# Will this change to a Trainium2 kernel pass its check?

The kernel runs 3 model parts in a row (bitnet, griffin, tinyllama) on the 8 cores of one Trainium2 chip. It is written with Tile and Bass and kept as a source tree under src/, which a build step joins into one file. The check builds it, runs it in the instruction-level simulator with the race detector on, and compares the outputs with a reference. The source before the change passes.

## The change

~~~diff
--- a/src/common/stream.py
+++ b/src/common/stream.py
@@ -1,6 +1,7 @@
 from concourse import bass
 from src.common.lines import Line, section
-RING = 8
+RING, DEPTH = 8, 2
+PARCEL = 32768
 SHARE = 16384
 THIN = 4096
 def near_far(f, t, src, view, cols=slice(None), out=slice(None)):
@@ -17,20 +18,23 @@
         self.turn = 0
         self.fine = False
     def issue(self, s, loads, after=None, engine=None, share=SHARE):
-        landed = []
-        engine = engine or self.f.nc.sync
+        flight, engine = [], engine or self.f.nc.sync
         if after and loads:
             engine.wait_ge(after[0].sem, after[1])
         for tensor, parts in loads:
-            line = self.ring[self.turn % RING]
-            self.turn += 1
-            if line.at:
-                engine.wait_ge(line.sem, line.at)
-            for out, src in (piece for part in parts for piece in self.pieces(*part, share)):
-                line.up(engine.dma_start(out=out, in_=src), 16)
-            s.finish(line, line.at, tensor)
-            landed.append((line, line.at))
-        return landed
+            pieces = [piece for part in parts for piece in self.pieces(*part, share)]
+            count = PARCEL // share if self.fine and len(parts[0][0].shape) == 3 else len(pieces)
+            for k in range(0, len(pieces), count):
+                line = self.ring[self.turn % RING]
+                self.turn += 1
+                if line.at:
+                    engine.wait_ge(line.sem, line.at)
+                if self.fine and len(flight) == DEPTH:
+                    engine.wait_ge(*flight.pop(0))
+                for out, src in pieces[k : k + count]:
+                    line.up(engine.dma_start(out=out, in_=src), 16)
+                flight.append((line.sem, line.at))
+                s.finish(line, line.at, tensor)
     def pieces(self, out, src, share):
         if not self.fine or len(out.shape) != 3 or out.shape[0] < 64:
             return [(out, src)]
--- a/src/schedule.py
+++ b/src/schedule.py
@@ -34,7 +34,7 @@
     f.vectors = f.place("vector", vectors.PLAN)
     with f.tc.manual_schedule(engines=ORDERED):
         bitnet(f, m, b, w, g, gw, e)
-        returned = griffin(f, b, g, gw, e, t, tw)
+        returned = griffin(f, b, g, gw, e, t, tw, griffin_loads.hidden(f, gw))
         tinyllama(f, e, t, tw, *returned)
 def bitnet(f, m, b, w, g, gw, e):
     hidden, lower = bitnet_loads.gate_weights(f, w), bitnet_loads.down_weights(f, w)
@@ -83,6 +83,7 @@
         wire.hops(pieces, STAGGERED)
         prepare.run(f, g)
         warm.wait(f, "hid", 8)
+        f.stream.load("behind_hid", griffin_loads.hidden(f, gw)[:2], behind=[b.remG])
         down.run(f, b, w, g)
         halves(wire, (g.xG0, g.xG1), (g.z0, g.z1), "s0 s1 r0 r1 h0 h1 q0 q1", rows=((g.stats0, g.row0), (g.stats1, g.row1)))
         down.run_rest(f, b, w)
@@ -101,21 +102,20 @@
     pieces = [Piece(landing, source[:]) for landing, source in zip(landings, sources)]
     pieces += [Piece(landing, row[:1, :], place=lambda t, r: t[r % 4 : r % 4 + 1]) for landing, row in rows]
     wire.hops(pieces, [("shrq".index(step[0]) % 2 + 1, int(step[1]) + 2 * (step[0] in "rq")) for step in order.split()], **home)
-def griffin(f, b, g, w, e, t, tw):
+def griffin(f, b, g, w, e, t, tw, hidden):
     k, _ = tiny_loads.past(f, e)
-    hidden = griffin_loads.hidden(f, w)
     with gather(f, spreads=[g.uG0, g.uG1]) as wire:
-        f.stream.load("behind_x0", griffin_loads.out(f, w) + hidden[:1], behind=g.xG1, share=THIN)
+        f.stream.load("behind_x0", griffin_loads.out(f, w) + hidden[2:3], behind=g.xG1)
         branches.run(f, g, w)
         halves(wire, (g.uG0, g.uG1), (g.u0, g.u1), "s0 h0 s1 h1")
         warm.wait(f, "u", 8, bank=1)
     with gather(f, spreads=[g.mG0, g.mG1, g.zG0, g.zG1, g.stats0, g.stats1], hops=2) as wire:
-        f.stream.load("behind_u", hidden[1:3], behind=g.uG1, share=THIN)
+        f.stream.load("behind_u", hidden[3:] + griffin_loads.down(f, w)[:1], behind=g.uG1)
         gates.run(f, g, w)
         halves(wire, (g.mG0, g.mG1), (g.m0, g.m1), "s0 h0 s1 h1")
         f.ids.read(f.nc.scalar)
         warm.wait(f, "m", 12)
-        f.stream.load("behind_m", hidden[3:], behind=g.mG1, share=THIN)
+        f.stream.load("behind_m", griffin_loads.down(f, w)[1:], behind=g.mG1, share=THIN)
         griffin_mix_out.run(f, g, w, b.y, 0)
         griffin_mix_out.run(f, g, w, b.y, 1)
         halves(wire, (g.zG0, g.zG1), (g.zz0, g.zz1), "s0 h0 s1 h1 r0 r1 q0 q1", rows=((g.stats0, g.row0), (g.stats1, g.row1)))
@@ -123,13 +123,13 @@
     own, last = f.place("griffin_back", griffin_back.PLAN), griffin_back.landing(f)
     hidG = (g.hidG10, g.hidG11, g.hidG00, g.hidG01)
     with gather(f, spreads=[*hidG, t.xG, e.stats], hops=2) as wire:
-        f.stream.load("behind_z1", [k] + griffin_loads.down(f, w) + tiny_loads.queries(f, tw)[:1], behind=g.zG1[:1])
+        f.stream.load("behind_z1", [k] + tiny_loads.queries(f, tw), behind=g.zG1[:1])
         griffin_gate_up.run(f, g, w)
         pieces = [Piece(landing, hid[:]) for landing, hid in zip(hidG, (g.hid10, g.hid11, g.hid00, g.hid01))]
         wire.hops(pieces, ((1, 0), (1, 1), (2, 0), (2, 1), (1, 2), (2, 2), (1, 3), (2, 3)))
         tiny_prepare.rotation(f, t)
         tiny_prepare.turn_keys(f, e, (0, 1, 2, 3), (1, 2, 3, 0))
-        late = tiny_loads.keys_values(f, tw) + tiny_loads.queries(f, tw)[1:] + tiny_loads.past(f, e)[1:]
+        late = tiny_loads.keys_values(f, tw) + tiny_loads.past(f, e)[1:]
         f.stream.load("behind_hid2", late, behind=[g.hidG11[0]])
         griffin_down.second(f, g, w, e)
         exchange(wire, (t.xG,), (e.z,), row=(e.stats, e.row))
~~~

## Review

The diff rewrites issue in src/common/stream.py, adding the flight list, DEPTH and PARCEL, and it removes the returned landed list. What do the rest of the stream class, pieces, load and the callers of issue inside this file look like, and does any of them use the returned list?

~~~text
$ cat -n src/common/stream.py | sed -n '1,70p'
1	from concourse import bass
2	from src.common.lines import Line, section
3	RING = 8
4	SHARE = 16384
5	THIN = 4096
6	def near_far(f, t, src, view, cols=slice(None), out=slice(None)):
7	    half, parts = src.shape[0] // 2, []
8	    for other in (False, True):
9	        rows = src[bass.ds(f.ids.die(f.nc.sync, other) * half, half), cols]
10	        n = t.shape[1] // 2
11	        parts.append((t[:, n * other : n * (other + 1), out], view(rows)))
12	    return (t, parts)
13	class Stream:
14	    def __init__(self, f):
15	        self.f = f
16	        self.ring = [Line(f.tc, f"load{i}") for i in range(RING)]
17	        self.turn = 0
18	        self.fine = False
19	    def issue(self, s, loads, after=None, engine=None, share=SHARE):
20	        landed = []
21	        engine = engine or self.f.nc.sync
22	        if after and loads:
23	            engine.wait_ge(after[0].sem, after[1])
24	        for tensor, parts in loads:
25	            line = self.ring[self.turn % RING]
26	            self.turn += 1
27	            if line.at:
28	                engine.wait_ge(line.sem, line.at)
29	            for out, src in (piece for part in parts for piece in self.pieces(*part, share)):
30	                line.up(engine.dma_start(out=out, in_=src), 16)
31	            s.finish(line, line.at, tensor)
32	            landed.append((line, line.at))
33	        return landed
34	    def pieces(self, out, src, share):
35	        if not self.fine or len(out.shape) != 3 or out.shape[0] < 64:
36	            return [(out, src)]
37	        rows = out.shape[1]
38	        count = min(rows, max(1, round(rows * (out.shape[0] // 16 * out.shape[2] * 2) / share)))
39	        spans = [slice(rows * k // count, rows * (k + 1) // count) for k in range(count)]
40	        return [(out[:, span], src[:, span]) for span in spans]
41	    def load(self, name, loads, engine=None, behind=(), share=SHARE):
42	        with section(self.f, name) as s:
43	            if behind:
44	                sp = self.f.nc.sync
45	                sp.keepalive_nop([sp.lower_ap(t[:]) for t in behind])
46	            self.issue(s, loads, engine=engine, share=share)
47	            if behind:
48	                s.finish(self.ring[(self.turn - 1) % RING], self.ring[(self.turn - 1) % RING].at, *behind)
~~~

Inside stream.py lines 1-48 load ignores the value returned by issue; callers elsewhere are still to be searched. The new issue calls s.finish once per parcel, so several times for one tensor and with different ring lines. From the import at line 2: what do Line.up and section.finish do with a repeated tensor, and is each earlier line kept?

~~~text
$ cat -n src/common/lines.py | sed -n '1,60p'
1	from contextlib import contextmanager
2	class Line:
3	    def __init__(self, tc, name):
4	        self.sem, self.at = tc.alloc_semaphore(name), 0
5	    def up(self, inst, by=1):
6	        inst.then_inc(self.sem, by)
7	        self.at += by
8	        return self.at
9	class Section:
10	    def __init__(self):
11	        self.done = {}
12	    def finish(self, line, value, *tensors):
13	        self.done.setdefault((line.sem, value), []).extend(t[:] for t in tensors)
14	@contextmanager
15	def section(f, name):
16	    lines = f.engines + f.stream.ring
17	    for line in lines:
18	        line.at = 0
19	    s = Section()
20	    with f.tc.tile_critical(name=name, done=s.done):
21	        yield s
22	        for line in lines:
23	            if line.at:
24	                s.done.setdefault((line.sem, line.at), [])
~~~

Section.finish at lines.py 12-13 keeps all pairs of semaphore and value, each with its list of tensors, and section resets line.at to 0 at lines 17-18. The changed issue thus names one tensor under several pairs. Where does tile_critical take the done map, and does it keep several pairs for one tensor?

~~~text
$ grep -rnE 'tile_critical|\bdone\b' lib/concourse
(library or docs, not printed)
~~~

The grep pointed to lib/concourse/tile_rust.pyi line 849, where tile_critical is declared with the type of done. What does the text there say of one tensor under several semaphore and value pairs?

~~~text
$ cat -n lib/concourse/tile_rust.pyi | sed -n '846,912p'
(library or docs, not printed)
~~~

The stub at tile_rust.pyi 849-855 shows done as a map from semaphore and value to a list of access patterns and says nothing of a tensor that stands under several pairs. From the same name tile_critical: which page of docs explains done?

~~~text
$ grep -rnE 'done=|\bdone\b.*(semaphore|tensor|tile|critical)|critical.*done' docs
(library or docs, not printed)
~~~

The page is 02-tile.md; by its line 147, a tile listed under more than one key of done counts as finished once each of those keys has been reached, and the values are relative to the start of the section. Repeated finish calls therefore keep every parcel. What do lines 135-165 require of the sections, and can an entry wait now block behind the new waits?

~~~text
$ cat -n docs/trainium-docs/programming-models/02-tile.md | sed -n '135,166p'
(library or docs, not printed)
~~~

For the diff itself: which lines of src/ use issue, load, fine and the returned list, and which lines name the load functions moved between sections (hidden, down, queries)?

~~~text
$ grep -rnE '\.issue\(|stream\.load\(|\.fine|landed|\.ring|queries\(|hidden\(|remG' src
src/griffin/loads.py:24:def hidden(f, w):
src/schedule.py:41:    f.stream.load("bitnet_tokens", bitnet_loads.tokens(f, m), engine=f.nc.scalar)
src/schedule.py:42:    f.stream.load("bitnet_first", [vectors.first_load(f)])
src/schedule.py:45:    f.stream.load("bitnet_tables", bitnet_loads.tables(f, m), engine=f.nc.scalar)
src/schedule.py:50:    f.stream.load("bitnet_heads", bitnet_loads.heads(f, w))
src/schedule.py:53:    f.stream.fine = True
src/schedule.py:76:    f.stream.load("behind_z", lower + griffin_loads.branches(f, gw), behind=b.zG2[:1])
src/schedule.py:78:    with gather(f, spreads=[b.hidG0, b.hidG1, b.hidG2, (b.remG, b.remG), g.xG0, g.xG1, g.stats0, g.stats1], hops=2) as wire:
src/schedule.py:80:        f.stream.load("behind_gate", griffin_loads.gate_r(f, gw) + griffin_loads.gate_i(f, gw), share=THIN)
src/schedule.py:82:        pieces.append(Piece((b.remG, b.remG), b.rem[:64, :], place=lambda t, r: t[64 * (r % 2) : 64 * (r % 2) + 64, r // 2]))
src/schedule.py:106:    hidden = griffin_loads.hidden(f, w)
src/schedule.py:108:        f.stream.load("behind_x0", griffin_loads.out(f, w) + hidden[:1], behind=g.xG1, share=THIN)
src/schedule.py:113:        f.stream.load("behind_u", hidden[1:3], behind=g.uG1, share=THIN)
src/schedule.py:118:        f.stream.load("behind_m", hidden[3:], behind=g.mG1, share=THIN)
src/schedule.py:126:        f.stream.load("behind_z1", [k] + griffin_loads.down(f, w) + tiny_loads.queries(f, tw)[:1], behind=g.zG1[:1])
src/schedule.py:132:        late = tiny_loads.keys_values(f, tw) + tiny_loads.queries(f, tw)[1:] + tiny_loads.past(f, e)[1:]
src/schedule.py:133:        f.stream.load("behind_hid2", late, behind=[g.hidG11[0]])
src/schedule.py:148:    f.stream.load("behind_x3", tiny_loads.out(f, w), behind=t.xG)
src/common/lines.py:16:    lines = f.engines + f.stream.ring
src/common/stream.py:16:        self.ring = [Line(f.tc, f"load{i}") for i in range(RING)]
src/common/stream.py:18:        self.fine = False
src/common/stream.py:20:        landed = []
src/common/stream.py:25:            line = self.ring[self.turn % RING]
src/common/stream.py:32:            landed.append((line, line.at))
src/common/stream.py:33:        return landed
src/common/stream.py:35:        if not self.fine or len(out.shape) != 3 or out.shape[0] < 64:
src/common/stream.py:46:            self.issue(s, loads, engine=engine, share=share)
src/common/stream.py:48:                s.finish(self.ring[(self.turn - 1) % RING], self.ring[(self.turn - 1) % RING].at, *behind)
src/tinyllama/loads.py:12:def queries(f, w):
src/bitnet/down.py:14:    t, landed = (w.wd0, w.wd1, w.wd2, w.wd3)[piece], (b.hidG0, b.hidG1, b.hidG2, (b.remG, b.remG))[piece][far]
src/bitnet/down.py:18:            rhs = moving(f, landed[:, k, :], j)[:, tokens]
src/bitnet/down.py:38:        s.finish(f.pe, f.pe.at, w.wd0, w.wd1, w.wd2, w.wd3, *b.hidG0, *b.hidG1, *b.hidG2, b.remG, f.banks[1])
src/bitnet/down.py:43:        s.finish(f.pe, ready, w.wd0, w.wd1, w.wd2, w.wd3, b.hidG0[1], b.hidG1[1], *b.hidG2, b.remG)
src/bitnet/plan.py:46:    "remG": ("wide", 15360, [128, 4, 320]),
src/bitnet/attend.py:80:        f.stream.issue(s, rides)
~~~

Page 02-tile.md lines 151-159 do not show that the new waits can never block. The grep shows issue also called at attend.py:80, and landed kept only inside issue. From griffin/loads.py:24, found by the grep: what tiles do hidden, down and out load, in what order?

~~~text
$ cat -n src/griffin/loads.py | sed -n '1,50p'
1	from src.common.stream import near_far
2	def piece(f, t, name, j, count):
3	    return near_far(f, t, f.ins[name], lambda rows: rows.rearrange("(r j p) c -> j p r c", j=count, p=128)[j])
4	def pieces(f, tensors, name):
5	    return [piece(f, t, name, j, len(tensors)) for j, t in enumerate(tensors)]
6	def narrow_pieces(f, tensors, name):
7	    loads = []
8	    for j, t in enumerate(tensors):
9	        parts = []
10	        for at in range(0, t.shape[2], 256):
11	            view = lambda rows: rows.rearrange("(r j p) c -> j p r c", j=len(tensors), p=128)[j]
12	            parts += near_far(f, t, f.ins[name], view, slice(at, at + 256), slice(at, at + 256))[1]
13	        loads.append((t, parts))
14	    return loads
15	def branches(f, w):
16	    u, y = pieces(f, (w.wu0, w.wu1), "griffin_w_u"), pieces(f, (w.wy0, w.wy1), "griffin_w_y")
17	    return [u[0], y[0], u[1], y[1]]
18	def gate_r(f, w):
19	    return pieces(f, (w.wr0, w.wr1), "griffin_w_r")
20	def gate_i(f, w):
21	    return pieces(f, (w.wi0, w.wi1), "griffin_w_i")
22	def out(f, w):
23	    return pieces(f, (w.wo0, w.wo1), "griffin_w_o")
24	def hidden(f, w):
25	    g, u = narrow_pieces(f, (w.wmg0, w.wmg1), "griffin_w_mgate"), narrow_pieces(f, (w.wmu0, w.wmu1), "griffin_w_mup")
26	    return [g[0], u[0], g[1], u[1]]
27	def down(f, w):
28	    return pieces(f, (w.wmd0, w.wmd1, w.wmd2, w.wmd3), "griffin_w_mdown")
~~~

Lines 24-28 of griffin/loads.py give wmg0, wmu0, wmg1, wmu1 in that order for hidden and wmd0 to wmd3 for down, so wmg0 and wmu0 now load before the BitNet down step that reads wd0 to wd3. The entry of remG in bitnet/plan.py names a region and an offset: which offsets and shapes do the plans in src/ give the weight tiles?

~~~text
$ grep -rnE '"(w[a-z0-9]+|k[a-zA-Z0-9]*|q[a-zA-Z0-9]*|v[a-zA-Z0-9]*|hidG?[0-9]*|gate[a-z0-9]*)": *\("?|f"w|"w[a-z]+[0-9{]' src
src/griffin/plan.py:41:    "wu": ("last", 0, 2, 256),
src/griffin/plan.py:42:    "wy": ("last", 8192, 2, 256),
src/griffin/plan.py:43:    "wr": ("stem", 19968, 2, 256),
src/griffin/plan.py:44:    "wi": ("stem", 0, 2, 256),
src/griffin/plan.py:45:    "wo": ("stem", 8192, 2, 256),
src/griffin/plan.py:46:    "wmg": ("front", 0, 2, 512),
src/griffin/plan.py:47:    "wmu": ("front", 16384, 2, 512),
src/griffin/plan.py:48:    "wmd": ("side", 0, 4, 256),
src/common/warm.py:8:    with section(f, f"warm_{name}") as s:
src/tinyllama/plan.py:8:    "k": ("deep", 0, [128, 24, 320]),
src/tinyllama/plan.py:9:    "v": ("deep", 15360, [128, 5, 24, 64]),
src/tinyllama/plan.py:10:    "kT": ("tail", 0, [128, 12, 640]),
src/tinyllama/plan.py:18:    "qn": ("front", 7264, [128, 4, 24]),
src/tinyllama/plan.py:19:    "kvn": ("front", 7456, [128, 24]),
src/tinyllama/plan.py:20:    "q": ("front", 7520, [128, 6, 96]),
src/tinyllama/plan.py:21:    "k2": ("front", 8672, [128, 24]),
src/tinyllama/plan.py:22:    "v2": ("front", 8736, [24, 2, 64]),
src/tinyllama/plan.py:36:    "wq0": ("last", 0, [128, 8, 512]),
src/tinyllama/plan.py:37:    "wq1": ("last", 8192, [128, 8, 512]),
src/tinyllama/plan.py:38:    "wkv": ("deep", 30720, [128, 16, 128]),
src/tinyllama/plan.py:39:    "wo": ("front", 24576, [128, 16, 256]),
src/bitnet/plan.py:17:    "k": ("pair", 5120, [128, 320]),
src/bitnet/plan.py:18:    "vT": ("pair", 5760, [128, 320]),
src/bitnet/plan.py:19:    "v": ("pair", 6400, [128, 3, 128]),
src/bitnet/plan.py:55:    "wkv0": ("front", 0, [128, 10, 256]),
src/bitnet/plan.py:56:    "wkv1": ("front", 5120, [128, 10, 256]),
src/bitnet/plan.py:57:    "wg0": ("deep", 0, [128, 8, 496]),
src/bitnet/plan.py:58:    "wu0": ("deep", 7936, [128, 8, 368]),
src/bitnet/plan.py:59:    "wg1": ("deep", 13824, [128, 8, 496]),
src/bitnet/plan.py:60:    "wu1": ("deep", 21760, [128, 8, 368]),
src/bitnet/plan.py:61:    "wg2": ("deep", 27648, [128, 4, 496]),
src/bitnet/plan.py:62:    "wu2": ("deep", 31616, [128, 4, 368]),
src/bitnet/plan.py:63:    "wd3": ("tail", 18432, [128, 4, 384]),
src/bitnet/plan.py:66:    WEIGHTS[f"wq{_i}"] = ("front", 10240 + 5120 * _i, [128, 10, 256])
src/bitnet/plan.py:67:    WEIGHTS[f"wo{_i}"] = ("side", 3840 * _i, [128, 5, 384])
src/bitnet/plan.py:69:    WEIGHTS[f"wd{_j}"] = ("tail", 6144 * _j, [128, 8, 384])
~~~

The grep shows wmg and wmu in region front, wmd in side and wq0, wq1 in last; it does not give region bases or all neighbours. From these region names: where are front, side and last given, and which other tiles do the plans put there?

~~~text
$ grep -rnE '"(front|side|last)"|[{( ](front|side|last)=|"wide":|"(stem|tail|deep|pair|wide)": *[0-9(]|(REGIONS|BASES|ZONES|AT) *=' src
src/griffin/gates.py:15:                opened = f.pe.up(feed(f, r, (w.wr0, w.wr1), landing, far, first=not far, last=bool(far)))
src/griffin/gates.py:16:                fed = f.pe.up(feed(f, i, (w.wi0, w.wi1), landing, far, first=not far, last=bool(far)))
src/griffin/down.py:15:            inst = feed(f, side_by_side(bank), weights[j], landings[j], far, first=far == j == 0, last=far == j == 1)
src/griffin/feed.py:1:def feed(f, outputs, weights, landing, far, first=False, last=False):
src/griffin/mix_out.py:12:            inst = feed(f, side_by_side(bank), (w.wo0, w.wo1), landing, far, first=not far, last=bool(far))
src/griffin/plan.py:12:        **landing(f"stats{_h}", "last", 16384 + 1024 * _h, [4, 128], F32),
src/griffin/plan.py:13:        f"row{_h}": ("last", 18432 + 512 * _h, [1, 128], F32),
src/griffin/plan.py:41:    "wu": ("last", 0, 2, 256),
src/griffin/plan.py:42:    "wy": ("last", 8192, 2, 256),
src/griffin/plan.py:46:    "wmg": ("front", 0, 2, 512),
src/griffin/plan.py:47:    "wmu": ("front", 16384, 2, 512),
src/griffin/plan.py:48:    "wmd": ("side", 0, 4, 256),
src/griffin/branches.py:32:    return feed(f, side_by_side(f.banks[banks[h]]), weights, (g.xG0, g.xG1)[h], far, first=not far, last=bool(far))
src/griffin/gate_up.py:28:        inst = feed(f, outputs, weights, (g.zG0, g.zG1)[h], far, first=not far, last=bool(far))
src/schedule.py:31:    m, b, w = f.place("front", FRONT), f.place("back", BACK), f.place("bitnet_w", WEIGHTS)
src/common/arena.py:6:    "stem": 28160,
src/common/arena.py:7:    "front": 32768,
src/common/arena.py:9:    "wide": 21120,
src/common/arena.py:10:    "side": 16384,
src/common/arena.py:11:    "pair": 16384,
src/common/arena.py:12:    "deep": 34816,
src/common/arena.py:13:    "tail": 21504,
src/common/arena.py:14:    "last": 21184,
src/tinyllama/plan.py:4:    "row": ("last", 19648, [1, 48], F32),
src/tinyllama/plan.py:7:    "sq": ("last", 19456, [128, 2, 48]),
src/tinyllama/plan.py:11:    "x": ("front", 14176, [64, 256]),
src/tinyllama/plan.py:15:    "mixG": ("front", 1536, [128, 4, 8, 24]),
src/tinyllama/plan.py:16:    "yG": ("front", 3072, [64, 8, 256]),
src/tinyllama/plan.py:17:    "rbc": ("front", 7168, [128, 24], F32),
src/tinyllama/plan.py:18:    "qn": ("front", 7264, [128, 4, 24]),
src/tinyllama/plan.py:19:    "kvn": ("front", 7456, [128, 24]),
src/tinyllama/plan.py:20:    "q": ("front", 7520, [128, 6, 96]),
src/tinyllama/plan.py:21:    "k2": ("front", 8672, [128, 24]),
src/tinyllama/plan.py:22:    "v2": ("front", 8736, [24, 2, 64]),
src/tinyllama/plan.py:23:    "p0": ("front", 8992, [128, 664]),
src/tinyllama/plan.py:24:    "p1": ("front", 10336, [128, 664]),
src/tinyllama/plan.py:25:    "pT": ("front", 11680, [128, 5, 192]),
src/tinyllama/plan.py:26:    "pTn": ("front", 13600, [24, 192]),
src/tinyllama/plan.py:27:    "mix": ("front", 13984, [128, 4, 24]),
src/tinyllama/plan.py:28:    "y": ("front", 14688, [64, 256]),
(56 lines in all)
~~~

Arena lines 6-14 give front, side and last each its own size, and griffin/plan.py puts in side just the wmd tiles among the lines printed, and stats and rows in last from 16384 up; the list was cut, so BitNet is open. From bitnet/plan.py: which BitNet tiles, b.y above all, lie in front, side or last?

~~~text
$ cat -n src/bitnet/plan.py | sed -n '1,72p'
1	from src.common.arena import F32, landing
2	FRONT = {
3	    "x0": ("stem", 0, [128, 2560]),
4	    "x1": ("stem", 5120, [128, 2560]),
5	    "x2": ("stem", 10240, [128, 2560]),
6	    "hT": ("stem", 15360, [128, 20, 320]),
7	    "junk": ("work", 0, [128, 2560]),
8	    "cs": ("work", 5120, [128, 2, 3, 64]),
9	    "css": ("work", 6656, [128, 2, 3, 128]),
10	    "turns": ("work", 8192, [128, 2, 320]),
11	    "ss": ("work", 9472, [128, 4], F32),
12	    "rs": ("work", 9504, [128, 4], F32),
13	    "xo": ("work", 9536, [128, 3, 256]),
14	    "xs": ("work", 11072, [128, 2, 128]),
15	    "xT": ("work", 12736, [128, 800]),
16	    "spare": ("last", 20224, [16, 4, 8, 8]),
17	    "k": ("pair", 5120, [128, 320]),
18	    "vT": ("pair", 5760, [128, 320]),
19	    "v": ("pair", 6400, [128, 3, 128]),
20	}
21	for _b in (0, 1):
22	    for _i, _n in enumerate(("swap", "t1", "t2", "q")):
23	        FRONT[f"{_n}{_b}"] = ("pair", 2560 * _b + 640 * _i, [128, 320])
24	    FRONT[f"p{_b}"] = ("pair", 7168 + 1408 * _b, [128, 704])
25	    FRONT[f"pT{_b}"] = ("pair", 9984 + 1152 * _b, [128, 576])
26	    FRONT[f"inv{_b}"] = ("work", 1280 * _b, [128, 320], F32)
27	    FRONT[f"peak{_b}"] = ("pair", 14848 + 96 * _b, [128, 4], F32)
28	for _h in range(4):
29	    FRONT[f"mix{_h}"] = ("pair", 12288 + 640 * _h, [128, 320])
30	    FRONT[f"mixG{_h}"] = ("wide", 5120 * _h, [128, 5, 320])
31	BACK = {
32	    "x1": ("work", 0, [128, 800], F32),
33	    "z0": ("work", 3200, [128, 320]),
34	    "z1": ("work", 3840, [128, 320]),
35	    "z2": ("work", 4480, [128, 160]),
36	    "sq": ("work", 4800, [128, 800]),
37	    "rbc": ("work", 6400, [128, 320], F32),
38	    "rem": ("work", 9600, [128, 320]),
39	    "y": ("work", 10240, [128, 2, 320]),
40	    "y2": ("work", 11520, [128, 160]),
41	    **landing("stats", "last", 16384, [4, 480], F32),
42	    "row": ("stem", 13312, [1, 480], F32),
43	    **landing("zG0", "stem", 0, [128, 4, 320]),
44	    **landing("zG1", "stem", 5120, [128, 4, 320]),
45	    **landing("zG2", "stem", 10240, [128, 4, 160]),
46	    "remG": ("wide", 15360, [128, 4, 320]),
47	}
48	for _j in range(3):
49	    BACK[f"hid{_j}"] = ("work", 7680 + 640 * _j, [128, 320])
50	    BACK.update(landing(f"hidG{_j}", "wide", 5120 * _j, [128, 4, 320]))
51	for _b in (0, 1):
52	    for _i, _n in enumerate(("g", "g2", "u")):
53	        BACK[f"{_n}{_b}"] = ("pair", 8192 + 1280 * (3 * _b + _i), [128, 320], F32)
54	WEIGHTS = {
55	    "wkv0": ("front", 0, [128, 10, 256]),
56	    "wkv1": ("front", 5120, [128, 10, 256]),
57	    "wg0": ("deep", 0, [128, 8, 496]),
58	    "wu0": ("deep", 7936, [128, 8, 368]),
59	    "wg1": ("deep", 13824, [128, 8, 496]),
60	    "wu1": ("deep", 21760, [128, 8, 368]),
61	    "wg2": ("deep", 27648, [128, 4, 496]),
62	    "wu2": ("deep", 31616, [128, 4, 368]),
63	    "wd3": ("tail", 18432, [128, 4, 384]),
64	}
65	for _i in range(4):
66	    WEIGHTS[f"wq{_i}"] = ("front", 10240 + 5120 * _i, [128, 10, 256])
67	    WEIGHTS[f"wo{_i}"] = ("side", 3840 * _i, [128, 5, 384])
68	for _j in range(3):
69	    WEIGHTS[f"wd{_j}"] = ("tail", 6144 * _j, [128, 8, 384])
~~~

BitNet's plan puts y in work and the down weights in tail; its front and side weights are wkv, wq and wo, so no moved target meets wd or b.y. Still open: does the new load behind_hid in src/schedule.py follow the sends it depends on, and is gw placed before it?

~~~text
$ cat -n src/schedule.py | sed -n '29,104p'
29	STAGGERED = ((1, 0), (1, 1), (2, 0), (1, 2), (2, 1), (1, 3), (2, 2), (2, 3))
30	def run(f):
31	    m, b, w = f.place("front", FRONT), f.place("back", BACK), f.place("bitnet_w", WEIGHTS)
32	    g, gw = f.place("griffin", GRIFFIN), f.place("griffin_w", GRIFFIN_WEIGHTS)
33	    e, t, tw = f.place("early", EARLY), f.place("late", LATE), f.place("tinyllama_w", TINYLLAMA_WEIGHTS)
34	    f.vectors = f.place("vector", vectors.PLAN)
35	    with f.tc.manual_schedule(engines=ORDERED):
36	        bitnet(f, m, b, w, g, gw, e)
37	        returned = griffin(f, b, g, gw, e, t, tw)
38	        tinyllama(f, e, t, tw, *returned)
39	def bitnet(f, m, b, w, g, gw, e):
40	    hidden, lower = bitnet_loads.gate_weights(f, w), bitnet_loads.down_weights(f, w)
41	    f.stream.load("bitnet_tokens", bitnet_loads.tokens(f, m), engine=f.nc.scalar)
42	    f.stream.load("bitnet_first", [vectors.first_load(f)])
43	    f.ids.read(f.nc.sync)
44	    tables.load_alone(f, tables.LOGS)
45	    f.stream.load("bitnet_tables", bitnet_loads.tables(f, m), engine=f.nc.scalar)
46	    consts.make(f)
47	    tiny_prepare.mask(f, e)
48	    lift.clear(f, m)
49	    f.ids.read(f.nc.vector)
50	    f.stream.load("bitnet_heads", bitnet_loads.heads(f, w))
51	    vectors.turn(f, True)
52	    lift.run(f, m, w)
53	    f.stream.fine = True
54	    mixed, mine = (m.mixG0, m.mixG1, m.mixG2, m.mixG3), (m.mix0, m.mix1, m.mix2, m.mix3)
55	    with gather(f, spreads=[(t, t) for t in mixed] + [b.zG0, b.zG1, b.zG2, b.stats], hops=3, spares=[m.spare[:]]) as wire:
56	        large = bitnet_loads.out_weights(f, w) + hidden[:1]
57	        small = bitnet_loads.own_columns(f, m) + vectors.rest_loads(f, 3)
58	        attend.first(f, m, w, [load for pair in zip(large, small) for load in pair] + hidden[1:])
59	        attend.step(f, m, w, 0)
60	        attend.step(f, m, w, 1)
61	        exchange_heads(f, wire, m, mixed, mine, (0, 1))
62	        down.clear_repeats(f, w)
63	        attend.step(f, m, w, 2)
64	        attend.last_softmax(f, m)
65	        f.ids.read(f.nc.tensor)
66	        mix_out.early(f, m, w, 0)
67	        attend.last_values(f, m)
68	        mix_out.early(f, m, w, 1)
69	        exchange_heads(f, wire, m, mixed, mine, (2, 3))
70	        lift.turn_own(f, m)
71	        vectors.turn(f, False)
72	        prepare.taps(f, g)
73	        mix_out.early(f, m, w, 2)
74	        mix_out.last(f, m, b, w)
75	        exchange(wire, (b.zG0, b.zG1, b.zG2), (b.z0, b.z1, b.z2), row=(b.stats, b.row))
76	    f.stream.load("behind_z", lower + griffin_loads.branches(f, gw), behind=b.zG2[:1])
77	    warm.wait(f, "z", 10)
78	    with gather(f, spreads=[b.hidG0, b.hidG1, b.hidG2, (b.remG, b.remG), g.xG0, g.xG1, g.stats0, g.stats1], hops=2) as wire:
79	        gate_up.run(f, b, w)
80	        f.stream.load("behind_gate", griffin_loads.gate_r(f, gw) + griffin_loads.gate_i(f, gw), share=THIN)
81	        pieces = [Piece(landing, hid[:]) for landing, hid in ((b.hidG0, b.hid0), (b.hidG1, b.hid1), (b.hidG2, b.hid2))]
82	        pieces.append(Piece((b.remG, b.remG), b.rem[:64, :], place=lambda t, r: t[64 * (r % 2) : 64 * (r % 2) + 64, r // 2]))
83	        wire.hops(pieces, STAGGERED)
84	        prepare.run(f, g)
85	        warm.wait(f, "hid", 8)
86	        down.run(f, b, w, g)
87	        halves(wire, (g.xG0, g.xG1), (g.z0, g.z1), "s0 s1 r0 r1 h0 h1 q0 q1", rows=((g.stats0, g.row0), (g.stats1, g.row1)))
88	        down.run_rest(f, b, w)
89	def exchange_heads(f, wire, m, landings, mixes, heads):
90	    pieces = []
91	    for h in heads:
92	        spare = (f.consts.zero[:16, :8], m.spare[:, h])
93	        pieces.append(Piece((landings[h], landings[h]), mixes[h][:], place=lambda t, r: t[:, r], senders=GROUPS, spare=spare))
94	    wire.hops(pieces, ((1, 0), (2, 0), (1, 1), (2, 1)))
95	def exchange(wire, landings, sources, row=None, **home):
96	    pieces = [Piece(landing, source[:]) for landing, source in zip(landings, sources)]
97	    if row:
98	        pieces.append(Piece(row[0], row[1][:1, :], place=lambda t, r: t[r % 4 : r % 4 + 1]))
99	    wire.hops(pieces, [(hop, i) for hop in (1, 2) for i in range(len(pieces))], **home)
100	def halves(wire, landings, sources, order, rows=(), **home):
101	    pieces = [Piece(landing, source[:]) for landing, source in zip(landings, sources)]
102	    pieces += [Piece(landing, row[:1, :], place=lambda t, r: t[r % 4 : r % 4 + 1]) for landing, row in rows]
103	    wire.hops(pieces, [("shrq".index(step[0]) % 2 + 1, int(step[1]) + 2 * (step[0] in "rq")) for step in order.split()], **home)
104	def griffin(f, b, g, w, e, t, tw):
~~~

The schedule lines place g and gw at line 32, before all loads, and put the remG hops at lines 82-83 ahead of the new load. The users of the TinyLlama tiles, the gather code and attend.py around line 80 were not read, so they stay open. Does the check agree that order, counts and memory hold?

## Verdict

1. issue now cuts fine 3-D loads into parcels, allows two unfinished parcels, and the schedule moves griffin and TinyLlama weights earlier.
2. Completion: one line per entry of loads guarded it. Now finish records each parcel; lines.py 12-13 keep every pair, and 02-tile.md line 147 requires all keys. The slices of stream.py 39-40 cover all rows. Closed.
3. Counts: reuse of a line still waits for line.at. In fine mode at most two entries wait in flight against RING 8, so a popped value belongs to a line not yet reused. Values restart in each section (lines.py 17-18), and for a semaphore listed in done, Tile raises the values of the body's own wait_ge by what that semaphore has counted when the section begins (02-tile.md line 157). Closed.
4. The returned landed list has no other user in the grep of src/. Closed.
5. Memory: wmg0 and wmu0 enter front, where BitNet keeps wkv and wq; down reads wd in tail. wmd0 enters side, where wo lay; b.y is in work. wq1 enters last at 8192, over wy, after branches.run; stats start at 16384. The second placement grep was cut, so TinyLlama tiles are partly open.
6. Deadlock weighs most: the sync engine now waits for landings, and behind_hid waits for remG. Its hops precede the load (schedule.py 82-83), and plain loads need no later instruction. The gather code and attend.py near line 80 were unread, so this stays open, but likely only costs time.

Forecast: passes.

## The check

~~~text
tile_stack_bitnet_griffin_tinyllama.py: 44 modules, 1831 lines
Relative error of output 0 in the simulator: 6.042e-03
Relative error of output 1 in the simulator: 7.666e-03
Relative error of output 2 in the simulator: 7.685e-03
1 passed
~~~

## What the pass rests on

The check passed, with three relative errors below 0.8 percent, so the forecast held; a pass does not settle the lines left unread. The safety of the parcels rests on the pairs that finish records for them. Does the kernel still order readers behind all parcels when just the first parcel of a tensor is listed in done?

In issue, finish runs once per parcel, so done names a weight tile under the pair of every parcel, and by 02-tile.md line 147 the tile is finished when all are reached. It guards readers on the tensor engine against slices still in flight. With finish kept just for the first parcel, later parcels on other ring lines are not part of a reader's wait. A matmul on such a weight should then race with a DMA write, unless a later tile's wait happens to cover it.

~~~diff
--- a/src/common/stream.py
+++ b/src/common/stream.py
@@ -34,7 +34,8 @@
                 for out, src in pieces[k : k + count]:
                     line.up(engine.dma_start(out=out, in_=src), 16)
                 flight.append((line.sem, line.at))
-                s.finish(line, line.at, tensor)
+                if k == 0:
+                    s.finish(line, line.at, tensor)
     def pieces(self, out, src, share):
         if not self.fine or len(out.shape) != 3 or out.shape[0] < 64:
             return [(out, src)]
~~~

Data race: the race detector should name a DMA write of a later parcel of a weight tile, issued by the sync engine, against a matmul that reads the tile. The build should still succeed.

~~~text
tile_stack_bitnet_griffin_tinyllama.py: 44 modules, 1832 lines
E   concourse.bass_interp.WorkerRaceCondition: Worker process crashed during simulation: 4 (exit code 1), 5 (exit code 1), 6 (exit code 1), 7 (exit code 1), 8 (exit code 1)
E   Worker 4 raised bass_rust.RaceCondition: Single-core race (core 3)
E   READ(timed_kernel/bitnet_w_wd3_177) without proper synchronization with prior op WRITE(timed_kernel/bitnet_w_wd3_177) that updates load6 to 176, but this READ only waited on load6 >= 160. The prior op is SDMA packets on HWDGE queue of SP (qSPDynamicHW) engines 0,1,2,3,4,5,6,7,8,9,10,11,12,13,14,15 (#71 on engine 0).
E   Prior Instruction I-7747 :  SP DMACopy wait:S[load6]>=160 out=[dt.bfloat16@timed_kernel/bitnet_w_wd3_177_set+98304:[[1536, 64], [384, 4], [1, 256]], R64[SP_bcreg0_lo:SP_bcreg0_hi]] in=[dt.bfloat16@bitnet_w_down_set:R[SP_tmp_32559][[2560, 64], [2211840, 4], [1, 256]], R64[SP_bcreg0_lo:SP_bcreg0_hi]] queue=qSPDynamicHW mode=Copy oob_is_err=True cce_op=AluOpType.bypass single_packet=False ant_dge_precooked=False  update:S[load6]+=16 layer=timed_kernel
E   Current Instruction I-11370 :  PE Matmult wait:S[collective_9_88]>=56 out=[dt.float32@bank0_set:[[512, 128], [1, 128]]] in=[dt.bfloat16@timed_kernel/back_remG_153_set:[[1280, 128], [1, 128]], dt.bfloat16@timed_kernel/bitnet_w_wd3_177_set:[[1536, 128], [1, 128]]] start_tensor_calc=False stop_tensor_calc=False tile_size=(128, 128) tile_position=(0, 0)  layer=timed_kernel
E   Prior WRITE AP: PhysicalAccessPattern(ap=[[1536, 64], [384, 4], [1, 256]], offset=98304, dtype=dt.bfloat16, dynamic_ap_info=None, memref='timed_kernel/bitnet_w_wd3_177', memsetref='timed_kernel/bitnet_w_wd3_177_set', shape_register=None, bass_ap=None)
E   Current READ AP: PhysicalAccessPattern(ap=[[1536, 128], [1, 128]], offset=0, dtype=dt.bfloat16, dynamic_ap_info=None, memref='timed_kernel/bitnet_w_wd3_177', memsetref='timed_kernel/bitnet_w_wd3_177_set', shape_register=None, bass_ap=None)
E   Shadow view of prior WRITE:782
E   Shadow view of current READ:1042
E   Prior Instruction Traceback:
E     File "test_sim_stack_bitnet_griffin_tinyllama.py", line 1161, in test_tile_stack_bitnet_griffin_tinyllama
E       _rtest()
E     File "test_sim_stack_bitnet_griffin_tinyllama.py", line 867, in test_tile_stack_bitnet_griffin_tinyllama
E       _ret = tile_stack_bitnet_griffin_tinyllama_kernel(tc, ins, outs)
E     File "src/main.py:8, in tile_stack_bitnet_griffin_tinyllama_kernel
E       schedule__run(common_frame__Frame(tc, ins, outs, stack))
E     File "src/schedule.py:36, in schedule__run
E       schedule__bitnet(f, m, b, w, g, gw, e)
E     File "src/schedule.py:76, in schedule__bitnet
E       f.stream.load("behind_z", lower + griffin_loads__branches(f, gw), behind=b.zG2[:1])
E     File "src/common/stream.py:51, in load
E       self.issue(s, loads, engine=engine, share=share)
E     File "src/common/stream.py:35, in issue
E       line.up(engine.dma_start(out=out, in_=src), 16)
E   Current Instruction Traceback:
E     File "test_sim_stack_bitnet_griffin_tinyllama.py", line 1161, in test_tile_stack_bitnet_griffin_tinyllama
E       _rtest()
E     File "test_sim_stack_bitnet_griffin_tinyllama.py", line 867, in test_tile_stack_bitnet_griffin_tinyllama
E       _ret = tile_stack_bitnet_griffin_tinyllama_kernel(tc, ins, outs)
E     File "src/main.py:8, in tile_stack_bitnet_griffin_tinyllama_kernel
E       schedule__run(common_frame__Frame(tc, ins, outs, stack))
E     File "src/schedule.py:36, in schedule__run
E       schedule__bitnet(f, m, b, w, g, gw, e)
E     File "src/schedule.py:87, in schedule__bitnet
E       bitnet_down__run(f, b, w, g)
E     File "src/bitnet/down.py:31, in bitnet_down__run
E       ready = [f.pe.up([bitnet_down__feed(f, b, w, bitnet_down__half(f, h), step) for step in bitnet_down__STEPS[-2:]][-1]) for h in (0, 1)]
E     File "src/bitnet/down.py:19, in bitnet_down__feed
E       inst = f.nc.tensor.matmul(out, lhsT=t[:, at, 128 * j : 128 * (j + 1)], rhs=rhs, start=opens and step == bitnet_down__STEPS[0] and k == 0, stop=step == bitnet_down__STEPS[-1] and k == 3, skip_group_check=True)
E   caused by RuntimeError: in instruction I-11370: OpDebugInfo(OpDebugInfoData { op_name: None, tensorizer_id: None, filename: Some("tile_stack_bitnet_griffin_tinyllama.py"), lineno: Some(765), bass_funcname: Some("bitnet_down__feed"), kernel_name: Some("test_tile_stack_bitnet_griffin_tinyllama:timed_kernel"), 
E   (The other workers' errors are in this exception's `raised`, and on stderr.)
1 failed
~~~

## Why

In the changed src/common/stream.py, issue splits a fine 3-D load into parcels, each on the next ring line, and calls s.finish for each. Section.finish in src/common/lines.py keeps every pair, and by 02-tile.md line 147 a tile listed under several keys of done is finished when all are reached. With finish kept for the first parcel alone, worker 4 raised RaceCondition: a matmul from src/bitnet/down.py read wd3 having waited for load6 >= 160, while a DMA write of wd3 from behind_z raises load6 to 176. The runs do not isolate the moved loads, the DEPTH wait or the memory placement. In these runs, the kernel passed where the pairs given to finish covered all DMA pieces of each loaded tensor, and raced where later parcels were left out.

Read before the verdict: src/common/stream.py:1-70, src/common/lines.py:1-60, lib/concourse/tile_rust.pyi:846-912, docs/trainium-docs/programming-models/02-tile.md:135-166, src/griffin/loads.py:1-50, src/bitnet/plan.py:1-72, src/schedule.py:29-104.
